# Will this change to a Trainium2 kernel pass its check?

The kernel runs 3 model parts in a row (olmo, olmoed, whisper) on the 8 cores of one Trainium2 chip. It is written with Tile and Bass and kept as a source tree under src/, which a build step joins into one file. The check builds it, runs it in the instruction-level simulator with the race detector on, and compares the outputs with a reference. The source before the change passes.

## The change

~~~diff
--- a/src/olmo/stages.py
+++ b/src/olmo/stages.py
@@ -131,7 +131,7 @@
     down_units(k, 1, (6, 7), copies(k, "ADAD"))
     return k.ex.let_go(*(t[0:1, 0:1] for t in k.part[0]))
 def first_rows(k, next_x):
-    k.fill.emit(4)
+    k.fill.emit(5)
     square_rows(k, fold_partials(k, 0, 1), 0)
     own_sums(k, 0, 0)
     own_rows(k, 0)
--- a/src/olmoed/down.py
+++ b/src/olmoed/down.py
@@ -36,14 +36,14 @@
         copy(out=k.y[:, HALF * n : HALF * (n + 1)], in_=ps_y[n][:])
 def last_expert_by_token(k):
     nc, s = k.nc, slice(CAP * (XC - 1), CAP * XC)
-    rows = k.tile("last_rows", [128, 4, 128], area="tail")
+    rows = k.tile("last_rows", [128, 4, 128], area="tail", at=0)
     blocks = [k.hid_all[:, TEAM - 1, 128 * i + s.start : 128 * (i + 1)] for i in range(4)]
     transposed(k, rows[s], k.turn([128, 4, 128], BF)[s], blocks, nc.vector.tensor_copy)
     yield
     ps = k.turn([128, 4, T])
     for i in range(4):
         nc.tensor.matmul(ps[:, i], lhsT=rows[s, i], rhs=k.put[s, TEAM - 1], start=True, stop=True)
-    out = k.tile("last_by_token", [128, 4, T], area="tail")
+    out = k.tile("last_by_token", [128, 4, T], area="tail", at=1)
     nc.scalar.copy(out=out[:], in_=ps[:])
     yield out
 def expert_rows(k, ps, r, x, i):
--- a/src/olmoed/experts.py
+++ b/src/olmoed/experts.py
@@ -21,7 +21,7 @@
 def token_rms(k):
     nc = k.nc
     k.tile("rstd2", [T, 1], F32, "slots")
-    sum_squares(k, k.rstd2[:], k.x2, k.tile("sq_junk2", [T, D], area="tail")[:])
+    sum_squares(k, k.rstd2[:], k.x2, k.tile("sq_junk2", [T, D], area="tail", at=0)[:])
     inv_rms(k, k.rstd2[:], k.rstd2[:], EPS, 1.0 / D)
     nc.scalar.preload_act_table_set("silu_and_others")
     nc.scalar.copy(out=k.tile("x2_cols", [T, DT], area="cols")[:], in_=k.x2[:, of_member(k, DT, TEAM)])
--- a/src/olmoed/loads.py
+++ b/src/olmoed/loads.py
@@ -30,9 +30,10 @@
         loads += block_loads(k, tiles, src, *GATE_UP_AT[name, c][e], 4)
         k.w |= {(name, e, 2 * c + h): getattr(k, t) for h, t in enumerate(tiles)}
     return loads
-def down_loads(k):
+def down_loads(k, xs):
     loads = []
-    for x, (area, at) in enumerate(DOWN_AT):
+    for x in xs:
+        area, at = DOWN_AT[x]
         src = by_partition(k.ins["w_down"][x])
         n = 4 if x < XT - 1 else 2
         for i in range(0, 4, n):
@@ -52,7 +53,8 @@
 def attention_loads(k):
     return [x for n in ("w_q", "w_k", "w_v") for x in head_loads(k, n)] + out_loads(k)
 def expert_loads(k):
-    return gate_up_loads(k, 0, "w_gate") + gate_up_loads(k, 0, "w_up") + gate_up_loads(k, 1, "w_gate", (0, 1))
+    loads = gate_up_loads(k, 0, "w_gate") + gate_up_loads(k, 0, "w_up") + gate_up_loads(k, 1, "w_gate", (0, 1))
+    return loads[:13], loads[13:]
 def late_expert_loads(k):
     return gate_up_loads(k, 1, "w_gate", (2, 3)) + gate_up_loads(k, 1, "w_up")
 
--- a/src/olmoed/plan.py
+++ b/src/olmoed/plan.py
@@ -13,10 +13,11 @@
     "xT": Span("turn", 0, 4),
     "junk": Span("turn", 12, 4),
     "rows": Span("turn", 20, 4),
-    "hidden": Span("turn", 0, 12, over=("xT",)),
-    "over_a": Span("turn", 12, over=("junk", "rows")),
+    "hidden": Span("turn", 0, 8, over=("xT",)),
+    "over_a": Span("mid", 0, 20, over=("mid", "early")),
     "over_c": Span("turn", 0, 12, over=("xT", "hidden")),
-    "tail": Span("turn", 12, over=("junk", "rows", "over_a")),
+    "tail": Span("turn", 8, 4, over=("over_c", "hidden")),
+    "turn": Span("turn", 12, over=("junk", "rows")),
     "x": Span("rest", 0, 4),
     "slots": Span("rest", 22.5, 3.5),
     "out": Span("rest", 26, 4),
@@ -30,7 +31,7 @@
     ("w_gate", 1): (("mid", 16), ("mid", 24), ("high", 0), ("high", 8)),
     ("w_up", 1): (("high", 16), ("high", 24), ("mid", 0), ("mid", 8)),
 }
-DOWN_AT = [("low", 4 * x) for x in range(16)]
+DOWN_AT = [("turn", 4 * x) for x in range(5)] + [("low", 4 * x) for x in range(11)]
 TURN = (0, 1, 2, 3, 4)
 BANK = {"warm": 5, "sums0": 6, "sums1": 7}
 def receive(k, before):
--- a/src/olmoed/stages.py
+++ b/src/olmoed/stages.py
@@ -3,7 +3,7 @@
 from src.olmoed.attention import (
     attend, norm_factors, raw_scores, rotation_tables, row_sum, send_row_sums, turn_heads, value_rows,
 )
-from src.olmoed.config import DC, F, T
+from src.olmoed.config import DC, F, T, XT
 from src.olmoed.constants import own_tokens, spread_expert_gain, spread_gates, spread_input_gain
 from src.olmoed.experts import exchange_hidden, gate_up_half, gather_tokens, hidden, token_rms
 from src.olmoed.loads import down_loads
@@ -36,13 +36,14 @@
     keep_warm(k, 8, "warm")
     attend(k)
 def partial_rows(k):
-    send_partial_rows(k)
+    return send_partial_rows(k)
+def routing(k):
     spread_gates(k)
     spread_expert_gain(k)
     assign_slots(k)
     slots_on_partitions(k)
     count_tokens(k)
-    keep_warm(k, 12, "warm")
+    keep_warm(k, 6, "warm")
 def finished_rows(k):
     send_residual_rows(k)
 def experts(k):
@@ -52,7 +53,7 @@
     k.ps_g, k.ps_u = k.turn([128, F]), k.turn([128, F])
     k.ps_last = [k.turn([128, F // 2]) for _ in range(2)]
     gate_up_half(k, 0)
-    k.stream(down_loads(k))
+    k.stream(down_loads(k, range(5, XT)))
     slot_scales(k)
     gate_up_half(k, 1, wait=WAIT_UP)
     hidden(k)
--- a/src/schedule.py
+++ b/src/schedule.py
@@ -14,32 +14,38 @@
 from src.whisper import plan as whisper_plan
 from src.whisper import stages as whisper_stages
 from src.whisper.config import T as TEXT
+from src.whisper.masks import masks_on_pool
 def run(olmo, olmoed, whisper):
     olmoed.tile("x", [P, D], area="x")
-    run_olmo(olmo, olmoed)
+    run_olmo(olmo, olmoed, whisper)
     run_olmoed(olmo, olmoed, whisper)
     run_whisper(olmo, olmoed, whisper)
-def run_olmo(olmo, olmoed):
+def run_olmo(olmo, olmoed, whisper):
     with olmo.ex.phase(olmo_plan.PHASE, [*olmo_plan.PHASE.tiles(olmo), olmoed.x]):
         olmo_stages.start(olmo)
         olmo_stages.queries_keys_values(olmo)
         olmo_stages.attention(olmo)
         olmo_stages.output_projection(olmo)
         olmoed_constants(olmoed)
-        olmoed.stream([olmoed_loads.small_load(olmoed), *olmoed_loads.attention_loads(olmoed)])
+        heads = olmoed_loads.attention_loads(olmoed)
+        olmoed.stream([olmoed_loads.small_load(olmoed), *heads[:4]])
         olmo_stages.hidden(olmo)
-        loads = olmoed_loads.expert_loads(olmoed)
-        olmoed.stream(loads[:3])
-        olmo_stages.first_sums(olmo)
+        sent = olmo_stages.first_sums(olmo)
+        olmoed.stream(heads[4:6], behind=sent)
         sent = olmo_stages.first_rows(olmo, olmoed.x)
-        olmoed.stream(loads[3:], behind=sent)
+        early, late = olmoed_loads.expert_loads(olmoed)
+        olmoed.stream(heads[6:] + early, behind=sent)
         olmoed_plan.receive(olmoed, olmo)
         olmoed_stages.prepare(olmoed)
         olmoed_stages.attention(olmoed)
-        olmoed_stages.partial_rows(olmoed)
+        sent = olmoed_stages.partial_rows(olmoed)
+        olmoed.stream(late, behind=sent)
+        olmoed_stages.routing(olmoed)
         olmoed.stream(olmoed_loads.late_expert_loads(olmoed))
         olmoed_stages.finished_rows(olmoed)
         olmo_stages.last_rows(olmo)
+        olmoed.stream(olmoed_loads.down_loads(olmoed, range(5)))
+        masks_on_pool(whisper)
         olmoed_stages.experts(olmoed)
 def run_olmoed(olmo, olmoed, whisper):
     overflow(olmoed)
@@ -55,11 +61,11 @@
         *_, first = add_halves(olmoed, olmoed.halves, whisper.x, range(3), slice(0, TEXT))
         whisper.stream(whisper_loads.input_loads(whisper), behind=first)
         sums_to_rank0(olmoed, olmoed.y, olmoed.halves, TEXT)
-    add_halves(olmoed, olmoed.halves, whisper.x, (3,), slice(0, TEXT))
-    add_halves(olmoed, olmoed.halves, whisper.x, range(4), slice(TEXT, P))
 def run_whisper(olmo, olmoed, whisper):
     with whisper.ex.phase(whisper_plan.PHASE, whisper_stages.receive_buffers(whisper)):
         whisper_stages.self_attention_half(whisper)
+        add_halves(olmoed, olmoed.halves, whisper.x, (3,), slice(0, TEXT))
+        add_halves(olmoed, olmoed.halves, whisper.x, range(4), slice(TEXT, P))
         whisper_stages.cross_attention_half(whisper)
         whisper_stages.last_norm(whisper)
         stores = [
--- a/src/whisper/stages.py
+++ b/src/whisper/stages.py
@@ -6,7 +6,7 @@
 from src.whisper.cross_kv import CrossKV
 from src.whisper.layernorm import ln_gathered, ln_input
 from src.whisper.loads import down_loads, query_loads, value_loads
-from src.whisper.masks import build_perm, copy_x_own, fills_on_pool, finish_masks, masks_on_pool
+from src.whisper.masks import build_perm, copy_x_own, fills_on_pool, finish_masks
 from src.whisper.mlp import mlp
 from src.whisper.plan import PHASE, PLAN
 from src.whisper.self_attn import project_qkv, self_attention, self_output
@@ -21,15 +21,14 @@
     return shared
 def prepare(k):
     k.maps("gates")
-    masks_on_pool(k)
     vector_tiles(k)
     k.side = Side(k, "const")
     build_perm(k)
     finish_masks(k)
 def start(k):
     k.fill = Fill()
+    k.gb_a = gain_bias_evac(k, "a", gain_bias_rows(k, "a", "k0"))[0]
     keep_warm(k, PLAN["warm0"], "S1")
-    k.gb_a = gain_bias_evac(k, "a", gain_bias_rows(k, "a", "k0"))[0]
 def self_attention_half(k):
     hT = ln_input(k)
     copy_x_own(k)
~~~

## Review

The diff changes the spans hidden, over_a and tail and adds the span turn in src/olmoed/plan.py. Which spans, areas and bank orders does the whole of that file set, and how does receive hand the memory over?

~~~text
$ cat -n src/olmoed/plan.py | sed -n '1,75p'
1	from src.common.arena import Span
2	from src.common.exchange import Phase
3	from src.common.isa import CORES
4	from src.olmo.plan import flat
5	from src.olmoed.config import DT, F, T, TEAM
6	AREAS = {
7	    "low": Span("low"),
8	    "mid": Span("mid"),
9	    "attn": Span("high"),
10	    "high": Span("high", over=("attn",)),
11	    "const": Span("const", 5.75, 2.25),
12	    "early": Span("mid", 0, 16, over=("mid",)),
13	    "xT": Span("turn", 0, 4),
14	    "junk": Span("turn", 12, 4),
15	    "rows": Span("turn", 20, 4),
16	    "hidden": Span("turn", 0, 12, over=("xT",)),
17	    "over_a": Span("turn", 12, over=("junk", "rows")),
18	    "over_c": Span("turn", 0, 12, over=("xT", "hidden")),
19	    "tail": Span("turn", 12, over=("junk", "rows", "over_a")),
20	    "x": Span("rest", 0, 4),
21	    "slots": Span("rest", 22.5, 3.5),
22	    "out": Span("rest", 26, 4),
23	    "over_b": Span("rest", 26, 12.75, over=("out",)),
24	    "late": Span("rest", 26, 12.75, over=("out", "over_b")),
25	    "cols": Span("rest", 38.75, 1),
26	}
27	GATE_UP_AT = {
28	    ("w_gate", 0): [("low", 8 * e) for e in range(4)],
29	    ("w_up", 0): [("low", 32 + 8 * e) for e in range(4)],
30	    ("w_gate", 1): (("mid", 16), ("mid", 24), ("high", 0), ("high", 8)),
31	    ("w_up", 1): (("high", 16), ("high", 24), ("mid", 0), ("mid", 8)),
32	}
33	DOWN_AT = [("low", 4 * x) for x in range(16)]
34	TURN = (0, 1, 2, 3, 4)
35	BANK = {"warm": 5, "sums0": 6, "sums1": 7}
36	def receive(k, before):
37	    k.st_every = before.ssq_all[0 : 2 * CORES]
38	    k.parts, k.x2, k.x2_tile = flat(before.y_all1), flat(before.y_all0), before.y_all0
39	    k.hid_all = k.parts.rearrange("p (r f) -> p r f", r=TEAM)
40	OVERFLOW = Phase("over_c", {"over_every": ([128, CORES, F],)}, sets=("over",))
41	SUMS = Phase("hidden", {"halves": ([T, CORES, DT],)}, sets=("y", "y_rest"))
~~~

The file gives the spans, GATE_UP_AT, DOWN_AT and two phases: SUMS lies in span hidden, OVERFLOW in over_c. Which lines place tiles in, or name phases over, the spans the diff moves, and where are the regions turn, mid and low defined?

~~~text
$ grep -rnE '"(over_a|over_b|over_c|tail|turn|hidden|late|mid|early|junk|rows|xT)"|Phase\(|OVERFLOW|SUMS|DOWN_AT' src
src/olmoed/stages.py:18:    k.tile("st", [T, 2], F32, "early")
src/olmoed/down.py:10:    dns = [k.tile(f"dn{n}", [128, DT], area="late") for n in range(2)]
src/olmoed/down.py:34:    k.tile("y", [T, DT], area="late")
src/olmoed/down.py:39:    rows = k.tile("last_rows", [128, 4, 128], area="tail")
src/olmoed/down.py:46:    out = k.tile("last_by_token", [128, 4, T], area="tail")
src/olmoed/experts.py:10:    k.hT = [k.tile(f"hT{n}", [128, 4, XC * CAP], area="late") for n in range(4)]
src/olmoed/experts.py:24:    sum_squares(k, k.rstd2[:], k.x2, k.tile("sq_junk2", [T, D], area="tail")[:])
src/olmoed/experts.py:46:    act, hid = k.tile("act", [128, F], F32, "late"), k.tile("hid", [128, F], area="late")
src/olmoed/experts.py:54:    k.tile("hidT", [128, 4, 128], area="late")
src/olmoed/experts.py:60:    k.ex.to_team(k.hid_all, src, "hidden", TEAM)
src/olmoed/routing.py:6:    mask = k.tile("mask", [T, n], area="early")
src/olmoed/routing.py:13:    take = k.tile("take_all", [T, n, CAP], area="early")
src/olmoed/routing.py:24:    mask = k.tile("count_mask", [16, 8 * X], area="early")
src/olmoed/routing.py:30:    count = k.tile("count", [1, X], F32, "early")
src/olmoed/overflow.py:9:from src.olmoed.plan import OVERFLOW
src/olmoed/overflow.py:20:    stage = [k.tile(f"over_w{i}", [128, 8, F], area="over_a") for i in range(2)]
src/olmoed/overflow.py:21:    team = k.tile("over_team", [128, TEAM, 4, T], area="over_a")
src/olmoed/overflow.py:22:    shared = OVERFLOW.tiles(k)
src/olmoed/overflow.py:26:        with k.ex.phase(OVERFLOW, shared):
src/olmoed/overflow.py:39:    hT = k.tile("over_hT", [128, KT, T], area="over_b")
src/olmoed/overflow.py:45:    rstd = k.tile("over_rstd", [T, 1], F32, "over_b")
src/olmoed/overflow.py:46:    sum_squares(k, rstd[:], k.x2, k.tile("over_junk", [T, D], area="over_b")[:])
src/olmoed/overflow.py:48:    gate = k.tile("over_gate", [T, XC], F32, "over_b")
src/olmoed/overflow.py:62:    act, hid = k.tile("over_act", [T, F], F32, "over_b"), k.tile("over_hid", [T, F], area="over_b")
src/olmoed/overflow.py:67:    hidT = k.tile("over_hidT", [128, 4, T], area="over_b")
src/olmoed/constants.py:32:    every = k.tile("gates_all", [T, X], F32, "early")
src/olmoed/plan.py:8:    "mid": Span("mid"),
src/olmoed/plan.py:12:    "early": Span("mid", 0, 16, over=("mid",)),
src/olmoed/plan.py:13:    "xT": Span("turn", 0, 4),
src/olmoed/plan.py:14:    "junk": Span("turn", 12, 4),
src/olmoed/plan.py:15:    "rows": Span("turn", 20, 4),
src/olmoed/plan.py:16:    "hidden": Span("turn", 0, 12, over=("xT",)),
src/olmoed/plan.py:17:    "over_a": Span("turn", 12, over=("junk", "rows")),
src/olmoed/plan.py:18:    "over_c": Span("turn", 0, 12, over=("xT", "hidden")),
src/olmoed/plan.py:19:    "tail": Span("turn", 12, over=("junk", "rows", "over_a")),
src/olmoed/plan.py:23:    "over_b": Span("rest", 26, 12.75, over=("out",)),
src/olmoed/plan.py:24:    "late": Span("rest", 26, 12.75, over=("out", "over_b")),
src/olmoed/plan.py:30:    ("w_gate", 1): (("mid", 16), ("mid", 24), ("high", 0), ("high", 8)),
src/olmoed/plan.py:31:    ("w_up", 1): (("high", 16), ("high", 24), ("mid", 0), ("mid", 8)),
src/olmoed/plan.py:33:DOWN_AT = [("low", 4 * x) for x in range(16)]
(94 lines in all)
~~~

The plan file imports Span from src/common/arena.py. How does the arena place a span, what does the over tuple do, and what happens to a region with no tuple naming it?

~~~text
$ cat -n src/common/arena.py | sed -n '1,80p'
1	from itertools import combinations, cycle
2	from typing import NamedTuple
3	from concourse import mybir
4	from src.common.isa import BF, F32, PSUM
5	KIB = 1024
6	ZONES = {"low": (0, 64), "mid": (64, 32), "high": (96, 32), "turn": (128, 32), "const": (160, 8), "rest": (168, 39.75)}
7	BANK_BYTES = 2048
8	class Span(NamedTuple):
9	    zone: str
10	    lo: float = 0
11	    size: float | None = None
12	    over: tuple = ()
13	    def range(self):
14	        start, whole = ZONES[self.zone]
15	        first = int((start + self.lo) * KIB)
16	        return first, first + int((whole - self.lo if self.size is None else self.size) * KIB)
17	def check_areas(layer, spans):
18	    for m, n in combinations(spans, 2):
19	        (a, b), (c, d) = spans[m].range(), spans[n].range()
20	        assert b <= c or d <= a or m in spans[n].over or n in spans[m].over, f"{layer}: areas {m} and {n} share bytes"
21	class Area:
22	    def __init__(self, pool, name, span):
23	        self.pool, self.name, self.places = pool, name, {}
24	        self.lo, self.hi = span.range()
25	        self.next = self.lo
26	    def tile(self, name, shape, dtype=BF, at=None):
27	        size = mybir.dt.size(dtype)
28	        for n in shape[1:]:
29	            size *= n
30	        size = -(-size // 32) * 32
31	        if at is not None:
32	            offset = self.lo + int(at * KIB)
33	        else:
34	            offset, room = self.places.setdefault(name, (self.next, size))
35	            assert size <= room, f"{name}: the first tile of this name was smaller"
36	            self.next = max(self.next, offset + room)
37	        assert self.lo <= offset and offset + size <= self.hi, f"{name}: area {self.name} is {offset + size - self.hi} bytes too small"
38	        return self.pool.tile(shape, dtype, name=name, tag=f"{name}_{offset}", offset=offset)
39	class Arena:
40	    def __init__(self, tc, stack):
41	        self.sbuf = stack.enter_context(tc.tile_pool(name="arena", bufs=1))
42	        self.psum = stack.enter_context(tc.tile_pool(name="banks", bufs=1, space=PSUM))
43	    def areas(self, layer, spans):
44	        check_areas(layer, spans)
45	        return {name: Area(self.sbuf, f"{layer}.{name}", span) for name, span in spans.items()}
46	    def bank(self, i, shape, dtype=F32, name="ps"):
47	        return self.psum.tile(shape, dtype, name=f"{name}_b{i}", tag=f"{name}_b{i}", offset=BANK_BYTES * i)
48	class Banks:
49	    def __init__(self, arena, names, turn):
50	        self.arena, self.names, self.turn = arena, names, cycle(turn)
51	    def tile(self, at, shape, dtype=F32, name="ps"):
52	        return self.arena.bank(self.names.get(at, at), shape, dtype, name)
53	    def next(self, shape, dtype=F32):
54	        return self.arena.bank(next(self.turn), shape, dtype)
~~~

The arena draws every area from one pool by byte offset: turn is 128 to 160 KiB, mid 64 to 96; without at=, a later tile of a name may not be larger than the first. The diff moves add_halves into the whisper phase. Does src/whisper/plan.py place whisper tiles over halves at turn 0 to 8, and what is its PHASE?

~~~text
$ cat -n src/whisper/plan.py | sed -n '1,60p'
1	from src.common.arena import Span
2	from src.common.exchange import Phase
3	from src.common.isa import F32
4	from src.whisper.config import COLS, GH, HALF, PAD, T
5	AREAS = {
6	    "early": Span("mid", 0, 64),
7	    "later": Span("low"),
8	    "act": Span("turn", 12),
9	    "act_m": Span("turn", 0, 8),
10	    "x": Span("turn", 8, 4),
11	    "const": Span("rest", 4, 4),
12	    "act_c": Span("rest", 8, 14),
13	    "recv": Span("rest", 23.75),
14	}
15	EARLY = ("w_k", "w_v", "w_q", "w_ck", "w_cq", "w_o")
16	BANK = {"k0": 0, "k1": 1, "k2": 2, "t0": 3, "S0": 4, "S0a": 4, "S0b": 5, "S1": 6, "S1a": 6, "S1b": 7}
17	PHASE = Phase(
18	    "recv",
19	    {
20	        **{name: ([128, n * (8 * HALF + PAD)],) for name, n in (("recs_f", 3), ("recmA", 1), ("recmB", 2))},
21	        "rec1": ([T, 8, 86], F32),
22	        "mrec": ([T, GH], F32),
23	        "orec": ([128, GH, HALF],),
24	        "rec2": ([T, 8, 86], F32),
25	        "recd0": ([T, 8, COLS // 2],),
26	        "recd1": ([T, 8, COLS // 2],),
27	        "recf": ([T, 8, COLS],),
28	    },
29	    sets=("mix", "x1", "maxima", "outputs", "mixA", "mixB", "x2", "down0", "down1", "rows"),
30	)
31	PLAN = {
32	    "warm0": 26, "warm_a": 3, "qkvw": 4, "e3w": 14, "e4w": 17, "e5w": 2, "ln_m": 4,
33	    "e1": 14, "e2": 18, "ln_c": 3, "cq": 2, "per_pair": 2,
34	    "rescale_at": 5,
35	    "piece": 1280,
36	    "kv_order": "T00 T01 T10 T11 T20 T21 K00 T30 K01 T31 K02 K03 T40 K04 T41 K05 K06 T50 K07 T51 K08 K09 "
37	                "K10 K11 K12 K13 K14 K15 K16 K17 K18 K19 H0 H2 H4 H6 H8 "
38	                "V00 V01 V10 V11 V20 V21 V30 V31 V40 V41 V50 V51",
39	    "v_evac": "AAADDD",
40	}
~~~

The diff moves two add_halves calls into the whisper phase in src/schedule.py. How do add_halves, sums_to_rank0, the SUMS phase and the calls between them stand in the source before the change, and with which tiles?

~~~text
$ cat -n src/schedule.py | sed -n '1,78p'
1	from src.common.handover import add_halves, store, store_slots, sums_to_all, sums_to_rank0
2	from src.common.isa import P
3	from src.common.order import follow
4	from src.olmo import plan as olmo_plan
5	from src.olmo import stages as olmo_stages
6	from src.olmo.config import D
7	from src.olmoed import loads as olmoed_loads
8	from src.olmoed import plan as olmoed_plan
9	from src.olmoed import stages as olmoed_stages
10	from src.olmoed.constants import constants as olmoed_constants
11	from src.olmoed.down import down
12	from src.olmoed.overflow import overflow
13	from src.whisper import loads as whisper_loads
14	from src.whisper import plan as whisper_plan
15	from src.whisper import stages as whisper_stages
16	from src.whisper.config import T as TEXT
17	def run(olmo, olmoed, whisper):
18	    olmoed.tile("x", [P, D], area="x")
19	    run_olmo(olmo, olmoed)
20	    run_olmoed(olmo, olmoed, whisper)
21	    run_whisper(olmo, olmoed, whisper)
22	def run_olmo(olmo, olmoed):
23	    with olmo.ex.phase(olmo_plan.PHASE, [*olmo_plan.PHASE.tiles(olmo), olmoed.x]):
24	        olmo_stages.start(olmo)
25	        olmo_stages.queries_keys_values(olmo)
26	        olmo_stages.attention(olmo)
27	        olmo_stages.output_projection(olmo)
28	        olmoed_constants(olmoed)
29	        olmoed.stream([olmoed_loads.small_load(olmoed), *olmoed_loads.attention_loads(olmoed)])
30	        olmo_stages.hidden(olmo)
31	        loads = olmoed_loads.expert_loads(olmoed)
32	        olmoed.stream(loads[:3])
33	        olmo_stages.first_sums(olmo)
34	        sent = olmo_stages.first_rows(olmo, olmoed.x)
35	        olmoed.stream(loads[3:], behind=sent)
36	        olmoed_plan.receive(olmoed, olmo)
37	        olmoed_stages.prepare(olmoed)
38	        olmoed_stages.attention(olmoed)
39	        olmoed_stages.partial_rows(olmoed)
40	        olmoed.stream(olmoed_loads.late_expert_loads(olmoed))
41	        olmoed_stages.finished_rows(olmoed)
42	        olmo_stages.last_rows(olmo)
43	        olmoed_stages.experts(olmoed)
44	def run_olmoed(olmo, olmoed, whisper):
45	    overflow(olmoed)
46	    shared = olmoed_plan.SUMS.tiles(olmoed)
47	    olmoed.nc.gpsimd.memset(olmoed.halves[TEXT:, 1:], 0.0)
48	    with olmoed.ex.phase(olmoed_plan.SUMS, shared):
49	        whisper_stages.prepare(whisper)
50	        whisper.stream(whisper_loads.first_loads(whisper))
51	        down(olmoed)
52	        sums_to_all(olmoed, olmoed.y, olmoed.halves, TEXT)
53	        whisper_stages.start(whisper)
54	        whisper.tile("x", [P, D], area="x")
55	        *_, first = add_halves(olmoed, olmoed.halves, whisper.x, range(3), slice(0, TEXT))
56	        whisper.stream(whisper_loads.input_loads(whisper), behind=first)
57	        sums_to_rank0(olmoed, olmoed.y, olmoed.halves, TEXT)
58	    add_halves(olmoed, olmoed.halves, whisper.x, (3,), slice(0, TEXT))
59	    add_halves(olmoed, olmoed.halves, whisper.x, range(4), slice(TEXT, P))
60	def run_whisper(olmo, olmoed, whisper):
61	    with whisper.ex.phase(whisper_plan.PHASE, whisper_stages.receive_buffers(whisper)):
62	        whisper_stages.self_attention_half(whisper)
63	        whisper_stages.cross_attention_half(whisper)
64	        whisper_stages.last_norm(whisper)
65	        stores = [
66	            store(olmo, olmo.out[0:P, :], olmoed.x[:], whisper.nc.sync),
67	            store_slots(olmo, olmo.out[P:, :], olmo.out_all, whisper.nc.sync),
68	            store(olmoed, olmoed.out[:, :], whisper.x[:], whisper.nc.sync),
69	        ]
70	        follow(whisper.tc, stores[0].ins, whisper.gates["ln_m"], "stores behind an exchange")
71	        whisper_stages.last_product(whisper)
72	    store(whisper, whisper.out[:, :], whisper.recf[:].rearrange("t r c -> t (r c)"), whisper.nc.sync)
~~~

The diff moves masks_on_pool, drops it from prepare and swaps gain_bias_evac with keep_warm in src/whisper/stages.py. In what order do the whisper stages allocate tiles and issue work around those places?

~~~text
$ cat -n src/whisper/stages.py | sed -n '1,75p'
1	from src.common.order import Fill
2	from src.common.place import Side
3	from src.common.products import keep_warm
4	from src.whisper.config import HALF, T
5	from src.whisper.cross_attn import cross_attention, cross_maxima, cross_output, cross_queries
6	from src.whisper.cross_kv import CrossKV
7	from src.whisper.layernorm import ln_gathered, ln_input
8	from src.whisper.loads import down_loads, query_loads, value_loads
9	from src.whisper.masks import build_perm, copy_x_own, fills_on_pool, finish_masks, masks_on_pool
10	from src.whisper.mlp import mlp
11	from src.whisper.plan import PHASE, PLAN
12	from src.whisper.self_attn import project_qkv, self_attention, self_output
13	from src.whisper.vectors import gain_bias_evac, gain_bias_rows, vector_tiles
14	def receive_buffers(k):
15	    shared = PHASE.tiles(k)
16	    for t, n in ((k.recs_f, 3), (k.recmA, 1), (k.recmB, 2)):
17	        k.nc.gpsimd.memset(t[:, 8 * n * HALF:], 0.0)
18	    k.recs = k.recs_f[:, 0:24 * HALF].rearrange("p (r c) -> p r c", r=8)
19	    k.recd = (k.recd0[:], k.recd1[:])
20	    k.nc.gpsimd.memset(k.recf[:, 1:], 0.0)
21	    return shared
22	def prepare(k):
23	    k.maps("gates")
24	    masks_on_pool(k)
25	    vector_tiles(k)
26	    k.side = Side(k, "const")
27	    build_perm(k)
28	    finish_masks(k)
29	def start(k):
30	    k.fill = Fill()
31	    keep_warm(k, PLAN["warm0"], "S1")
32	    k.gb_a = gain_bias_evac(k, "a", gain_bias_rows(k, "a", "k0"))[0]
33	def self_attention_half(k):
34	    hT = ln_input(k)
35	    copy_x_own(k)
36	    fills_on_pool(k)
37	    k.kv = CrossKV(k)
38	    keep_warm(k, PLAN["warm_a"], "S1")
39	    qkv = project_qkv(k, hT)
40	    keep_warm(k, PLAN["qkvw"], "S1", 256)
41	    self_attention(k, *qkv)
42	    k.stream(query_loads(k), behind=k.gates["mix"])
43	    k.fill.emit(PLAN["e1"])
44	    self_output(k)
45	    k.fill.emit(PLAN["e2"])
46	def cross_attention_half(k):
47	    hT = ln_gathered(k, k.rec1, k.gb_c, k.perm[:], "c")
48	    k.stream(value_loads(k), behind=k.gates["ln_c"])
49	    cross_queries(k, hT)
50	    diag = cross_maxima(k)
51	    k.stream(down_loads(k), behind=k.gates["maxima"])
52	    cross_attention(k, diag)
53	    cross_output(k)
54	def last_norm(k):
55	    k.hT_m = ln_gathered(k, k.rec2, k.gb_m, k.c.ident[0:T, 0:T], "m")
56	def last_product(k):
57	    mlp(k, k.hT_m)
~~~

Whisper's early, act and recv spans lie at 64 to 128, 140 to 160 and 191.75 KiB up; x is at 136. No whisper tile was shown at halves yet. Which engines do add_halves, sums_to_rank0 and sums_to_all in src/common/handover.py use?

~~~text
$ cat -n src/common/handover.py | sed -n '1,75p'
1	from src.common.isa import ALU, CORES
2	def rows_to_all(k, rows, x):
3	    k.ex.swap(x[:], rows, "x", repeat="R (t b) c -> S (R t) (b c)", sizes={"b": 8})
4	def sums_to_all(k, y, halves, rows):
5	    k.ex.swap(halves[0:rows], y[0:rows], "y", repeat="R p f -> S p R f")
6	def sums_to_rank0(k, y, halves, rows):
7	    k.nc.gpsimd.tensor_copy(halves[rows:, 0], y[rows:])
8	    k.ex.to_rank0(halves[rows:], "y_rest")
9	def add_halves(k, halves, x, ms, rows):
10	    die, w = CORES // 2, halves.shape[2]
11	    add = lambda m: k.nc.vector.tensor_tensor(out=x[rows, w * m : w * (m + 1)], in0=halves[rows, m], in1=halves[rows, die + m], op=ALU.add)
12	    return [add(m) for m in ms]
13	def store_slots(k, out, slots, queue=None):
14	    return store(k, out.rearrange("(r t) (b c) -> (t b) r c", r=CORES, b=8), slots, queue)
15	def store(k, out, rows, queue=None):
16	    return (queue or k.nc.scalar).dma_start(out=out, in_=rows)
~~~

The stages file shows masks_on_pool, ln_input, copy_x_own and project_qkv in the order before the change. Which whisper lines place tiles by area or bank?

~~~text
$ grep -rnE 'k\.tile\(|k\.bank\(|k\.x\b|\.ps\(|"act_m"|"act"|"act_c"|def |k\.x\[' src/whisper
src/whisper/cross_attn.py:10:def cross_queries(k, hTs):
src/whisper/cross_attn.py:12:    qps = k.bank("S0a", name="q_ps")
src/whisper/cross_attn.py:24:def cross_maxima(k):
src/whisper/cross_attn.py:27:    mloc = k.tile("mloc", [T, GH], F32, "act")
src/whisper/cross_attn.py:30:        S = {s: k.bank(f"S{s}", [128, 2, 512], name="sc_ps") for s in heads}
src/whisper/cross_attn.py:41:    k.tile("mb", [T, GH], area="const")
src/whisper/cross_attn.py:44:def rescale(k):
src/whisper/cross_attn.py:46:    theirs, top, a = k.tile("mb_r", [T, GH], area="const"), k.tile("top", [T, GH], F32, "const"), k.tile("a", [T, GH], F32, "const")
src/whisper/cross_attn.py:52:    ps = k.bank("t0", name="a_ps")
src/whisper/cross_attn.py:54:    A = k.tile("A", [128, GH, T], F32, "act_c")
src/whisper/cross_attn.py:57:def weigh_frames(k, diag):
src/whisper/cross_attn.py:59:    pT = k.tile("pT_c", [128, NKT, GH * T], area="act_c")
src/whisper/cross_attn.py:60:    ol = k.bank("k2", name="ol_ps")
src/whisper/cross_attn.py:62:    def scores(t):
src/whisper/cross_attn.py:63:        st = k.bank(("S0a", "S0b", "S1a", "S1b")[t % 4], name="st_ps")
src/whisper/cross_attn.py:69:    def weighted(t):
src/whisper/cross_attn.py:84:def cross_attention(k, diag):
src/whisper/cross_attn.py:88:    oth, own = k.tile("oth", [128, GH, HALF], area="act"), k.tile("own", [128, GH, HALF], F32, "act")
src/whisper/cross_attn.py:92:    osum, rl = k.tile("osum", [128, GH, HALF], F32, "act"), k.tile("rl_c", [64, GH, HALF], F32, "act")
src/whisper/cross_attn.py:106:def cross_output(k):
src/whisper/cross_attn.py:109:    yps = k.bank("t0", name="y2_ps")
src/whisper/cross_attn.py:121:    nc.vector.tensor_tensor(k.tile("x2", [T, COLS], F32, "act_m")[:], yps[0:T, 0:COLS], k.x1r[:], ALU.add)
src/whisper/stages.py:14:def receive_buffers(k):
src/whisper/stages.py:22:def prepare(k):
src/whisper/stages.py:29:def start(k):
src/whisper/stages.py:33:def self_attention_half(k):
src/whisper/stages.py:46:def cross_attention_half(k):
src/whisper/stages.py:54:def last_norm(k):
src/whisper/stages.py:56:def last_product(k):
src/whisper/cross_kv.py:8:    def __init__(self, k):
src/whisper/cross_kv.py:10:        self.memT = k.tile("memT", [128, KT, KEYS], area="later")
src/whisper/cross_kv.py:11:        self.KTp = k.tile("KTp", [128, 3, KEYS], area="later")
src/whisper/cross_kv.py:16:    def need_keys(self):
src/whisper/cross_kv.py:20:    def need_values(self, t):
src/whisper/cross_kv.py:25:    def frames(self, half):
src/whisper/cross_kv.py:27:    def mem_tiles(self, t, half):
src/whisper/cross_kv.py:30:        ps = k.bank(at, [128, 5, 128], BF, "memT_ps")
src/whisper/cross_kv.py:35:    def keys(self, half, i):
src/whisper/cross_kv.py:39:            self.kp = [k.bank((("k0", "k1"), ("k2", "t0"))[half][p], name="k_ps") for p in range(2)]
src/whisper/cross_kv.py:48:    def last_head_keys(self, first, _):
(138 lines in all)
~~~

The add_halves calls now stand after self_attention_half and its self_output. Which banks and tiles, by line, do self_attention and self_output take in src/whisper/self_attn.py?

~~~text
$ cat -n src/whisper/self_attn.py | sed -n '30,95p'
30	def diagonals(k, ident, x, name):
31	    n = x.shape[0]
32	    d = k.tile(name, [n, GH, n], area="act")
33	    k.nc.vector.tensor_tensor(d[:], bcast_lead(ident, GH), bcast_mid(x[:], n), ALU.mult)
34	    return d
35	def head_at(h):
36	    return (h // 2, h % 2) if h < 4 else (2, 1)
37	def self_attention(k, kT, v):
38	    nc, QB, ident, ones = k.nc, k.QBs, k.c.ident, k.c.ones
39	    s_ps, t_ps = k.bank("S1a", name="sa_ps"), k.bank("S1b", name="st_s_ps")
40	    s5 = s_ps[0:HALF, 0:GH * T].rearrange("q (h k) -> q h k", h=GH)
41	    nc.tensor.matmul(s5[:], ident[0:HALF, 0:HALF], bcast_lead(k.maskq[:], GH), start=True, stop=False)
42	    for h in range(GH):
43	        p, s = head_at(h)
44	        nc.tensor.matmul(s5[:, h, :], QB[:, p, s, :], kT[:, p, :], start=False, stop=(h == GH - 1))
45	    gb = gain_bias_rows(k, "cm", "k1")
46	    nm = k.tile("nm_s", [HALF, GH], F32, "const")
47	    row_max(k, nm[:], s5[:])
48	    diag = diagonals(k, ident[0:HALF, 0:HALF], nm, "diag_s")
49	    k.gb_c, k.gb_m = gain_bias_evac(k, "cm", gb)
50	    tq = GH * HALF
51	    t5 = t_ps[0:T, 0:tq]
52	    nc.tensor.matmul(t5.rearrange("k (h q) -> k h q", h=GH), ident[0:T, 0:T], bcast_lead(k.maskk[:], GH), start=True, stop=False)
53	    for p in range(3):
54	        q = QB[:, p, p // 2:, :].rearrange("d s t -> d (s t)")
55	        nc.tensor.matmul(t5[:, 2 * HALF * p:min(2 * HALF * (p + 1), tq)], kT[:, p, :], q, start=False, stop=False)
56	    nc.tensor.matmul(t5, ones[0:HALF, 0:T], diag[:].rearrange("q h t -> q (h t)"), start=False, stop=True)
57	    pT = k.tile("pT_s", [T, GH, HALF], area="act")
58	    exponents(k, pT[:], t5.rearrange("k (h q) -> k h q", h=GH))
59	    O, L = k.bank("S0a", [128, 3, HALF], name="o_s_ps"), k.bank("S0b", [128, 3, HALF], name="l_s_ps")
60	    def per_head(dst, src):
61	        for h in range(GH):
62	            lo, n = 64 * (h % 2), (1 if h < 4 else 2)
63	            nc.tensor.matmul(dst[lo:lo + 64 * n, h // 2, :], src(h, n), pT[:, h, :], start=True, stop=True)
64	    rl = k.tile("rl_s", [128, 3, HALF], F32, "act")
65	    per_head(L, lambda h, n: ones[0:T, 0:64 * n])
66	    inverse = inverse_ln(k, rl[:], L[:])
67	    next(inverse)
68	    per_head(O, lambda h, n: v[:, h:h + n, :].rearrange("t h d -> t (h d)"))
69	    next(inverse)
70	    k.gates["mix"] = nc.vector.tensor_tensor(k.mix[:].rearrange("p t b -> p b t"), O[:], rl[:], ALU.mult)
71	    k.ex.swap(k.recs, k.mix[:].rearrange("p t b -> p (t b)"), "mix", repeat=GATHER)
72	def self_output(k):
73	    nc = k.nc
74	    yps = k.bank("t0", name="y1_ps")
75	    y, at = yps[:, 0:COLS], [(g, b) for g in range(4) for b in range(3)]
76	    open_with_bias(k, y, "b_o")
77	    nc.tensor.matmul(y, k.c.ident[0:T, :], k.x_own[:], start=False, stop=False)
78	    mixT = lambda i: k.recs_f[:, 288 * at[i][0] + at[i][1]:288 * at[i][0] + at[i][1] + 3 * 127 + 1:3]
79	    contract(k, y, mixT, lambda i: k.w_o[:, *at[i], :], range(len(at)), first=False)
80	    pay = residual_payload(k, yps[0:T, 0:COLS], "1")
81	    k.ex.swap(k.rec1[:], pay[:], "x1", repeat=GATHER)
82	    x1 = k.tile("x1", [T, COLS], F32, "act_m")
83	    nc.scalar.copy(x1[:], yps[0:T, 0:COLS])
84	    k.x1b, k.x1r = split_residual(k, x1, "1")
~~~

Line 82 of self_attn.py puts x1 in act_m, turn 0 to 8, where SUMS in hidden puts halves; the moved add_halves reads halves after that. How do the libraries order a new tile against an overlapping one used later?

~~~text
$ grep -rnE '[Rr]eleased? (tile|before|after)|after (it )?(was |is |has been )?release|[Oo]verlap.*(tile|slot|alloc|offset)|use.after|released_tile|stale|def (release|_?alloc)[a-z_]*\(|deadlock' lib/concourse
(library or docs, not printed)
~~~

No printed line gives the rule for a tile used after a newer one took its bytes. Do the docs state when a tile gives up its slot?

~~~text
$ grep -rnE '[Rr]eleas|deadlock|overlap|same (slot|bytes|tag)|last use|program order' docs
(library or docs, not printed)
~~~

The moved add_halves now reads halves after the SUMS phase closes and inside whisper's phase. What do phase, swap and to_rank0 in src/common/exchange.py do with the shared tiles, such as a hold that outlives the block or a wait before the peers write?

~~~text
$ cat -n src/common/exchange.py | sed -n '1,80p'
1	from contextlib import contextmanager
2	from typing import NamedTuple
3	import concourse.bass as bass
4	from src.common.isa import BF, CHIP, CORES, ENG
5	from src.common.route import ALL_ENGINES, ARMS, PORTS, Core, port_rows
6	GATHER = "R p f -> S p R f"
7	GATHER_ROWS = "R p f -> S (R p) f"
8	class Phase(NamedTuple):
9	    area: str
10	    buffers: dict
11	    sets: tuple
12	    reuse: dict = {}
13	    def tiles(self, k):
14	        return [k.tile(name, shape, *(dtype or (BF,)), area=self.area) for name, (shape, *dtype) in self.buffers.items()]
15	class Exchange:
16	    def __init__(self, tc):
17	        self.tc, self.cc, self.phases = tc, None, 0
18	    @contextmanager
19	    def phase(self, phase, shared):
20	        self.phases += 1
21	        with self.tc.collective(replica_groups=CHIP, shared_outs=[t[:] for t in shared], sems=len(phase.sets)) as self.cc:
22	            self.sems, self.reuse = dict(zip(phase.sets, self.cc.sems)), phase.reuse
23	            self.sent, self.opened, self.arrived, self.counts = {}, {}, {}, {}
24	            yield
25	    def _sem(self, name):
26	        own = self.reuse.get(name, name)
27	        if name not in self.opened:
28	            before = [n for n in self.opened if self.reuse.get(n, n) == own]
29	            between = lambda n: self.opened[n] > self.arrived[before[-1]] and n in self.arrived
30	            assert not before or any(between(n) for n in self.sent if n not in before), f"{name}: semaphore of {before[-1]} in use"
31	            self.opened[name] = len(self.opened) + len(self.arrived)
32	        return self.sems[own]
33	    def _await(self, name, inc, dsts):
34	        sem = self._sem(name)
35	        self.cc.wait_inc(sem, inc, acquire=dsts)
36	        self.arrived[name] = len(self.opened) + len(self.arrived)
37	        self.counts[name] = inc + max((n for other, n in self.counts.items() if self._sem(other) is sem), default=0)
38	    def send(self, dst, src, name, **pattern):
39	        assert name not in self.arrived, f"{name} has arrived"
40	        sem, (incs, dsts) = self._sem(name), self.sent.setdefault(name, ([], []))
41	        incs.append(self.cc.remote_dma_broadcast_einops(dst, src, remote_sem=sem, **pattern))
42	        dsts.append(dst)
43	    def arrive(self, name):
44	        incs, dsts = self.sent[name]
45	        self._await(name, sum(incs), dsts)
46	    def swap(self, dst, src, name, **pattern):
47	        self.send(dst, src, name, **pattern)
48	        self.arrive(name)
49	    def let_go(self, *places):
50	        return [self.tc.nc.gpsimd.tensor_copy(place, place) for place in places][-1]
51	    def gate(self, name):
52	        assert self.phases == 1, "only the first phase starts at 0"
53	        return self._sem(name).sem, self.counts[name]
54	    def _arms(self):
55	        for arm in self.tc.SwitchCoreId(engines=[ENG.Pool], n=ARMS):
56	            yield Core(arm)
57	    def to_rank0(self, slots, name):
58	        sem = self._sem(name)
59	        for core in self._arms():
60	            if core.rank:
61	                to, slot = core.peer(0), slots[:, core.rank, :]
62	                self.cc.remote_dma(slot, slots[:, 0, :], remote_sem=sem, pid=to.pid, routing_id=to.rid, dma_engine_mask=to.mask)
63	            else:
64	                total = sum(core.mask(r, 0).bit_count() for r in range(1, CORES))
65	                self.cc.wait_inc(sem, total, acquire=[slots[:, 1:, :]])
66	    def to_pair(self, moves, name, acquire):
67	        sem, share = self._sem(name), PORTS // len(moves)
68	        for core in self._arms():
69	            assert core.peer(core.rank ^ 1).mask == ALL_ENGINES
70	            dsts = [core.dst(core.rank ^ 1, dst, sem) for dst, _ in moves]
71	            masks = [((1 << share) - 1) << (share * i) for i in range(len(moves))]
72	            self.cc.remote_dma_fused([
73	                bass.RemoteDMATransfer(dma_engine_mask=mask, srcs=[bass.Src(src)], dsts=[dst])
74	                for mask, dst, (_, src) in zip(masks, dsts, moves)
75	            ])
76	        self._await(name, PORTS, acquire)
77	    def to_team(self, every, src, name, team):
78	        sem, busy = self._sem(name), 4
79	        for core in self._arms():
80	            me, pieces = core.rank % team, [[] for _ in range(PORTS)]
~~~

The docs point to 02-tile.md line 48, by which tiles placed with offset= can share bytes, and the first write of one is held until every tile written earlier on those bytes is used for the last time; exchange.py lines 18 to 24 show no hold past the block. Whether the scheduler may lift the late adds above x1 was not shown. Does the check stop on that wait?

## Verdict

1. The change repacks turn, moves five down loads and the masks earlier, and moves the last add_halves calls after self_attention_half.
2. SUMS (src/olmoed/plan.py line 41) puts halves in hidden, at turn 0. Whisper's act_m (src/whisper/plan.py line 9) is turn 0 to 8. self_attn.py line 82 places x1 there and line 83 writes it on the scalar engine.
3. Before, the adds at schedule.py lines 58 and 59 read halves ahead of x1, so x1 waited for finished readers. Now those vector-engine adds (handover.py line 11) are issued after x1.
4. x1 therefore waits for the late adds of halves, while split_residual at line 84 takes x1 ahead of them, on an engine not shown yet. If the order is kept, x1 waits for the adds, and line 84 for x1. This weighs most: likely a cycle. Open: whether the scheduler may lift the adds, and the body of split_residual.
5. The new over_a is mid 0 to 20, over gate and up weights with c = 1 in GATE_UP_AT (gate of expert 0, up of experts 2 and 3); tail at turn 8 to 12 is clear of hidden at 0 to 8; the five down tiles of 4 KiB fill turn 12 to 32. Their loads against junk and rows are open, likely ordered by tile waits.
6. Open and weighed lower: the bytes of the earlier masks, the split expert loads against attention weights, and the bank order in start.

Forecast: deadlock.

## The check

~~~text
tile_stack_olmo_olmoed_whisper.py: 49 modules, 2277 lines
E   concourse.bass_interp.DeadlockException: Deadlock detected!
E   Tile pay_1_3683 (needed by I-3684, InstTensorCopy from src/whisper/layernorm.py:46) is waiting for a slot of tag 'pay_1_131072' of pool 'arena' (bufs=1); live tiles on the bytes of that tag's free slots: halves_2974.
E   Tile vbT_b3_3725 (needed by I-3726, InstMatmult from src/whisper/vectors.py:37) is waiting for a slot of tag 'vbT_b3' (without tag= or offset=, a tile's tag is its name) of pool 'banks' (bufs=1); live tiles on the bytes of that tag's free slots: y1_ps_b3_3668.
E   If tiles on the same bytes must be live at the same time, give one of them other bytes, for example with offset= or a larger ring window.
Core 0 deadlocked waiting for tile slot pay_1_3683 (space=SB, bytes=45056, tag=Some("pay_1_131072_arena_95")) in I-3684
Core 0 deadlocked waiting for tile slot vbT_b3_3725 (space=PSUM, bytes=262144, tag=Some("vbT_b3_banks_98")) in I-3726
(cores stuck: [0]; every core's waits and its program are in check.log)
1 failed
~~~

## Finding the cause

The build stopped with pay_1, needed by src/whisper/layernorm.py line 46, waiting for the bytes at 131072 where halves is live. Which tiles do lines 1 to 60 of layernorm.py put in act_m, and what do ln_input and residual_payload read?

~~~text
$ cat -n src/whisper/layernorm.py | sed -n '1,60p'
1	from src.common.isa import AF, ALU, BF, F32
2	from src.common.norms import inv_rms
3	from src.common.products import keep_warm, transposes
4	from src.whisper.config import COLS, D, EPS, KT, PAD, T
5	from src.whisper.plan import PLAN
6	EVAC = (("D", (0, 1, 2)), ("A", (3, 4)), ("D", (5, 6, 7)), ("A", (8, 9)))
7	READY = (0, 3, 1, 4, 2, 5, 8, 6, 9, 7)
8	def rstd_of(k, mv, tag):
9	    rstd = k.tile("rstd_" + tag, [T, 1], F32, "const")
10	    inv_rms(k, rstd[:], mv[:, 1:2], EPS)
11	    return rstd
12	def transpose_h(k, h, gb, perm, tag):
13	    nc, (gain, bias) = k.nc, gb
14	    flat = k.tile("hT_" + tag, [128, KT * T + PAD], area="act_m" if tag == "m" else "act")
15	    nc.gpsimd.memset(flat[:, KT * T:], 0.0)
16	    hT = flat[:, 0:KT * T].rearrange("p (k t) -> p k t", k=KT)
17	    views = []
18	    for (_, ks), at in zip(EVAC, ("S0a", "S1a", "S0b", "S1b")):
19	        ps = k.bank(at, [128, len(ks), T], BF, f"tr_{tag}{at}")
20	        views.append(ps)
21	        transposes(k, ps, [h[:, i::KT] for i in ks], perm)
22	    if tag == "c":
23	        k.fill.emit(PLAN["ln_c"])
24	    if tag == "m":
25	        keep_warm(k, PLAN["ln_m"], "t0")
26	    for (eng, ks), ps in zip(EVAC, views):
27	        for n, i in enumerate(ks):
28	            if eng == "D":
29	                nc.vector.tensor_scalar(hT[:, i, :], ps[:, n, :], gain[:, i:i + 1], bias[:, i:i + 1], ALU.mult, ALU.add)
30	            else:
31	                nc.scalar.activation(hT[:, i, :], ps[:, n, :], AF.Identity, bias=bias[:, i:i + 1], scale=gain[:, i:i + 1])
32	    return flat, hT
33	def ln_input(k):
34	    v, x = k.nc.vector, k.x[0:T, 0:D]
35	    st, mv = k.tile("st_a", [T, 4, 6], F32, "const"), k.tile("mv_a", [T, 2], F32, "const")
36	    for i in range(4):
37	        v.bn_stats(st[:, i, :], x[:, 320 * i:320 * (i + 1)])
38	    v.bn_aggr(mv[:], st[:])
39	    rstd = rstd_of(k, mv, "a")
40	    h = k.tile("h_a", [T, D], area="act")
41	    v.tensor_scalar(h[:], x, mv[:, 0:1], rstd[:], ALU.subtract, ALU.mult)
42	    return transpose_h(k, h, k.gb_a, k.perm[:], "a")
43	def residual_payload(k, ps, tag):
44	    pay = k.tile("pay_" + tag, [T, 86], F32, "act_m")
45	    pb = pay[:].bitcast(BF)[:, 0:COLS]
46	    k.nc.vector.tensor_copy(pb, ps)
47	    k.nc.vector.bn_stats(pay[:, 80:86], pb)
48	    return pay
49	def split_residual(k, x, tag):
50	    xb, rest = k.tile("xb_" + tag, [T, COLS], area="act_m"), k.tile("xr_" + tag, [T, COLS], F32, "act_m")
51	    k.nc.gpsimd.tensor_copy(xb[:], x[:])
52	    k.nc.gpsimd.tensor_tensor(rest[:], x[:], xb[:], ALU.subtract)
53	    return xb, rest
54	def ln_gathered(k, rec, gb, perm, tag):
55	    v = k.nc.vector
56	    mv = k.tile("mv_" + tag, [T, 2], F32, "const")
57	    k.gates["ln_" + tag] = v.bn_aggr(mv[:], rec[:, :, 80:86])
58	    rstd = rstd_of(k, mv, tag)
59	    x = rec[:].bitcast(BF)[:, :, 0:COLS]
60	    h = k.tile("h_" + tag, [T, D], area="act_m" if tag == "m" else "act")
~~~

The diff moved the adds behind self_attention_half, and pay_1 now waits for halves. Does check.log list what holds halves, and which instructions are stuck on which tile or engine?

~~~text
$ grep -rnE 'halves|handover|schedule.py|pay_1' check.log
102:Core 0, ins I-3756, InstTensorTensor from src/common/handover.py:11 deadlocked waiting for instruction I-3730, InstTensorCopy from src/whisper/vectors.py:39 to start in instruction I-3756
103:Core 0, ins I-3757, InstTensorTensor from src/common/handover.py:11 deadlocked waiting for instruction I-3756, InstTensorTensor from src/common/handover.py:11 to start in instruction I-3757
104:Core 0, ins I-3758, InstTensorTensor from src/common/handover.py:11 deadlocked waiting for instruction I-3757, InstTensorTensor from src/common/handover.py:11 to start in instruction I-3758
105:Core 0, ins I-3759, InstTensorTensor from src/common/handover.py:11 deadlocked waiting for instruction I-3758, InstTensorTensor from src/common/handover.py:11 to start in instruction I-3759
106:Core 0, ins I-3760, InstTensorTensor from src/common/handover.py:11 deadlocked waiting for instruction I-3759, InstTensorTensor from src/common/handover.py:11 to start in instruction I-3760
108:Core 0, ins I-3762, InstBNStatsAggregate from src/whisper/layernorm.py:57 deadlocked waiting for instruction I-3760, InstTensorTensor from src/common/handover.py:11 to start in instruction I-3762
1552:Core 0, ins I-4451, InstDMACopy from src/common/handover.py:16 deadlocked waiting for instruction I-4414, InstBNStatsAggregate from src/whisper/layernorm.py:57 to complete in instruction I-4451
1553:Core 0, ins I-4451, InstDMACopy from src/common/handover.py:16 deadlocked waiting for instruction I-4943, InstRemoteWaitInc from src/common/stream.py:25 to start in instruction I-4451
1554:Core 0, ins I-4452, InstDMACopy from src/common/handover.py:16 deadlocked waiting for instruction I-4451, InstDMACopy from src/common/handover.py:16 to start in instruction I-4452
1555:Core 0, ins I-4453, InstDMACopy from src/common/handover.py:16 deadlocked waiting for instruction I-3757, InstTensorTensor from src/common/handover.py:11 to complete in instruction I-4453
1556:Core 0, ins I-4453, InstDMACopy from src/common/handover.py:16 deadlocked waiting for instruction I-3758, InstTensorTensor from src/common/handover.py:11 to complete in instruction I-4453
1557:Core 0, ins I-4453, InstDMACopy from src/common/handover.py:16 deadlocked waiting for instruction I-3759, InstTensorTensor from src/common/handover.py:11 to complete in instruction I-4453
1558:Core 0, ins I-4453, InstDMACopy from src/common/handover.py:16 deadlocked waiting for instruction I-3756, InstTensorTensor from src/common/handover.py:11 to complete in instruction I-4453
1559:Core 0, ins I-4453, InstDMACopy from src/common/handover.py:16 deadlocked waiting for instruction I-3760, InstTensorTensor from src/common/handover.py:11 to complete in instruction I-4453
1560:Core 0, ins I-4453, InstDMACopy from src/common/handover.py:16 deadlocked waiting for instruction I-4452, InstDMACopy from src/common/handover.py:16 to start in instruction I-4453
[cut]
~~~

layernorm.py line 44 puts pay_1 in act_m and line 46 writes it on the vector engine; check.log lines 102 to 106 show the five adds waiting, one behind another, behind vectors.py line 39. Does the kernel build and pass once the adds stand between self_attention and self_output?

The scheduler names pay_1 at byte 131072, needed by src/whisper/layernorm.py line 46, with halves still live there. act_m and hidden both start at the foot of turn. self_output calls residual_payload, whose copy into pay_1 runs on the vector engine. The change moved the last five add_halves instructions, also vector instructions and the last readers of halves, from before the whisper phase to after self_attention_half. The vector order is kept, so the copy waits for halves to be given up, while the adds stand behind the copy: a cycle. check.log lines 102 to 106 show the adds waiting for the instruction ahead to start. The second slot message, vbT on bank 3, waits for y1_ps, which that blocked copy reads. The moved lines in src/schedule.py set it off.

~~~diff
--- a/src/schedule.py
+++ b/src/schedule.py
@@ -66,6 +66,7 @@
         whisper_stages.self_attention_half(whisper)
         add_halves(olmoed, olmoed.halves, whisper.x, (3,), slice(0, TEXT))
         add_halves(olmoed, olmoed.halves, whisper.x, range(4), slice(TEXT, P))
+        whisper_stages.attention_output(whisper)
         whisper_stages.cross_attention_half(whisper)
         whisper_stages.last_norm(whisper)
         stores = [
--- a/src/whisper/stages.py
+++ b/src/whisper/stages.py
@@ -39,6 +39,7 @@
     keep_warm(k, PLAN["qkvw"], "S1", 256)
     self_attention(k, *qkv)
     k.stream(query_loads(k), behind=k.gates["mix"])
+def attention_output(k):
     k.fill.emit(PLAN["e1"])
     self_output(k)
     k.fill.emit(PLAN["e2"])
~~~

The build should succeed, since the five adds then precede the copy into pay_1 on the vector engine, and y1_ps is given up in turn. The check likely passes; the adds still stand behind the first layer norm and the mix exchange.

~~~text
tile_stack_olmo_olmoed_whisper.py: 49 modules, 2279 lines
Relative error of output 0 in the simulator: 4.606e-03
Relative error of output 1 in the simulator: 5.827e-03
Relative error of output 2 in the simulator: 6.940e-03
1 passed
~~~

The fix was run again with one part left out at a time (lines of the changed kernel):
- src/schedule.py:69: needed; without it: E   AttributeError: 'common_program__Layer' object has no attribute 'x1b'
- src/whisper/stages.py:42: needed; without it: 

## Why

The change failed at the build, in Tile's scheduler. It put the last five add_halves instructions in src/schedule.py behind self_attention_half. They read halves, which starts at byte 131072, as does pay_1 in whisper's act_m. The vector copy into pay_1 at src/whisper/layernorm.py line 46 waited for halves to be given up, while the vector adds stood behind that copy: a cycle. The patch split self_output and the fills e1 and e2 off into attention_output, called after the adds, and the check passed. That run bears out the order, though it moved the fills too and does not separate them. In these runs, the vector adds that read halves held when issued before the vector copy into pay_1 on the same bytes, and failed when issued after it.

Read before the verdict: src/olmoed/plan.py:1-75, src/common/arena.py:1-80, src/whisper/plan.py:1-60, src/schedule.py:1-78, src/whisper/stages.py:1-75, src/common/handover.py:1-75, src/whisper/self_attn.py:30-95, src/common/exchange.py:1-80.
